# Will this change to a Trainium2 kernel pass its check?

The kernel runs 4 model parts in a row (falcon, t5enc, olmo, t5dec) on the 8 cores of one Trainium2 chip. It is written with Tile and Bass and kept as a source tree under src/, which a build step joins into one file. The check builds it, runs it in the instruction-level simulator with the race detector on, and compares the outputs with a reference. The source before the change passes.

## The change

~~~diff
--- a/src/olmo/layer.py
+++ b/src/olmo/layer.py
@@ -163,6 +163,7 @@
     def final_rows(self, begin_next, load_more):
         begin_next(0)
         own_sums(self, 0, 4)
+        begin_next(1)
         own_rows(self, 0)
         rows0 = self.tile("rows0", [P, CW])
         norm_and_add(self, 0, 0, rows0[:])
@@ -170,7 +171,7 @@
         load_more(self.ex.last_send)
         self.ex.settle("part")
         self.store(self.out[0:P, :], self.x_next)
-        begin_next(1)
+        begin_next(2)
         own_sums(self, 1, 2)
         own_rows(self, 1)
         fo = self.bank(3, [P, CW], F32, "fo")
--- a/src/olmo/plan.py
+++ b/src/olmo/plan.py
@@ -13,7 +13,7 @@
     "xT": 58, **{f"{name}{i}": 66 + 4 * i + n for n, name in enumerate(TABLES) for i in range(NT)},
     "wd0": 58, "wd1": 66, "wd2": 50, "wd3": 196,
     "grow": 87, "gm8": 88.5, "ang4": 89, "comb": 90, "rep8": 90.53125, "sel4": 90.78125,
-    "wo0": 91, "wo1": 81, "late": 96, "sums": 100,
+    "wo0": 91, "wo1": 81.75, "late": 96, "sums": 100,
     **{f"w{name}{n}": at + 4 * j for n, at in enumerate((116, 124, 132, 140, 96, 104)) for j, name in enumerate("gu")},
     "wg6": 148, "wu6": 156,
 }
--- a/src/schedule.py
+++ b/src/schedule.py
@@ -34,8 +34,8 @@
         with stage("t5enc.feed_forward"):
             x = t5enc.feed_forward(*olmo.early())
     with olmo.exchange(t5enc.late_landings(), LATE_SLOTS):
-        with stage("t5enc.late_hidden"):
-            t5enc.late_hidden(olmo.ex)
+        with stage("t5enc.late"):
+            t5enc.late(olmo.ex)
         with stage("olmo.qkv"):
             olmo.qkv(x)
         with stage("olmo.attention"):
--- a/src/t5dec/layer.py
+++ b/src/t5dec/layer.py
@@ -25,8 +25,9 @@
     def begin(self, part):
         if part == 0:
             attention_tiles(self)
-        memory_units(self, UNITS_A[part])
-        if part == 1:
+        if part < 2:
+            memory_units(self, UNITS_A[part])
+        else:
             gains(self, "g_a", [P, KD], "o (p k) -> o k p", 5)
     def exchange(self):
         landing_tiles(self)
--- a/src/t5dec/self_attention.py
+++ b/src/t5dec/self_attention.py
@@ -1,7 +1,7 @@
 from src.common.arena import flat
 from src.common.exchange import gather_slots
 from src.common.hw import ALU, BF, CW, D, F32, KD, P, half_rows
-from src.common.norms import column_to_rows, inv_sqrt, square_sums
+from src.common.norms import column_to_rows, inv_sqrt_on_act, square_sums
 from src.common.products import evacuate, onto_tokens, times_rows, transpose_gained
 from src.common.softmax import exponents, negated_row_max, open_with_mask
 from src.t5dec.config import EPS, HL, T
@@ -20,8 +20,8 @@
     banks = [st.bank(4 + part, [P, 8, T], BF, f"hps{part}") for part in range(2)]
     transpose_gained(st, banks, st.tile("hT", [P, KD, T]), st.x, st.g_a)
 def x_scales(st, ssq, bank):
-    rs, ms, scale = (st.tile(name, [P, 1], F32) for name in ("rs1", "rs1_ms", "scale1"))
-    inv_sqrt(st, rs[:], ssq[:], 1.0 / D, EPS, tmp=ms[:])
+    rs, scale = (st.tile(name, [P, 1], F32) for name in ("rs1", "scale1"))
+    inv_sqrt_on_act(st, rs[:], ssq[:], 1.0 / D, EPS)
     st.nc.vector.tensor_scalar(out=scale[:], in0=rs[:], scalar1=0.125, scalar2=None, op0=ALU.mult)
     ps = st.bank(bank, [P, T], name="rsb1_ps")
     column_to_rows(st, ps[:], [rs[:]], st.consts.identf[:], st.tile("rsb1", [P, T], F32)[:])
--- a/src/t5enc/config.py
+++ b/src/t5enc/config.py
@@ -32,8 +32,8 @@
     A8 M3 A9 N4 P10 Y3 P11 X1 M4 A10 A11 F0.0 N5 O2 O3 M5
 """
 FEED_FORWARD = """
-    F0.1 X2 F0.2 F0.3 X3 O4 O5 X4 F0.4 X5 I0 G1 G2 L1 G3 D0 D1 W0 L0 G4 W1 D2 D3 L2 W2 W3
+    F0.1 X2 F0.2 F0.3 X3 O4 O5 X4 F0.4 X5 I0 Z0 G1 Z1 G2 Z2 L1 G3 Z3 D0 D1 W0 L0 G4 W1
 """
-LATE_HIDDEN = "G5 L3"
+LATE = "Z4 D2 D3 L2 W2 W3 G5 Z5 L3"
 LATE_ROWS = ((4, 0, 256), (5, 0, 128), (5, 128, 256))
 
--- a/src/t5enc/ffn.py
+++ b/src/t5enc/ffn.py
@@ -47,7 +47,7 @@
 def group_of(i):
     return f"ffn{i % 2}"
 def send_hid(e, i):
-    if i in range(2, NT - 1):
+    if i in (2, 3):
         e.ex.settle(group_of(i))
     e.spread("hid", i, hid_view(e, i), e.hid[i % N_SEND][:], settle=group_of(i))
     e.nc.gpsimd.nop()
--- a/src/t5enc/layer.py
+++ b/src/t5enc/layer.py
@@ -10,13 +10,13 @@
 from src.common.softmax import exponents
 from src.t5enc.attention import attend, normalize, scores, send_mix, softmax, transpose_p
 from src.t5enc.config import (
-    ATTENTION, DH, FEED_FORWARD, HANDED, HAND_OVER, LATE_HIDDEN, LATE_ROWS, NF, NT, START,
+    ATTENTION, DH, FEED_FORWARD, HANDED, HAND_OVER, LATE, LATE_ROWS, NF, NT, START,
 )
 from src.t5enc.ffn import down, ffn_unit, ffn_up, send_hid, send_out, store_out
 from src.t5enc.oproj import ffn_columns, ffn_row, ffn_stats, project_o, residual_t, send_xy
 from src.t5enc.plan import (
-    LATE, O_BANK, PLAN, PT_BANKS, RINGS, SCRATCH, SLOTS, S_BANKS, ZONE, attention_tiles, bias_loads, down_loads,
-    exchange_tiles, first_tiles, gain_loads, hid_view, mix_view, out_view, qkv_loads, up_loads,
+    O_BANK, PLAN, PT_BANKS, RINGS, SCRATCH, SLOTS, S_BANKS, ZONE, attention_tiles, bias_loads, down_loads,
+    LATE_HID, exchange_tiles, first_tiles, gain_loads, hid_view, mix_view, out_view, qkv_loads, up_loads,
 )
 from src.t5enc.qkv import first_k, project_qk, project_v, row_broadcast, row_stats, scale_qk, transpose_x
 class Encoder(Layer):
@@ -66,19 +66,19 @@
         run(FEED_FORWARD, steps)
         return Handed([out_view(self, i) for i in range(HANDED)], own=self.own_rows)
     def late_landings(self):
-        return [hid_view(self, NT - 1), *(out_view(self, i) for i in LATE)]
-    def late_hidden(self, ex):
+        return [*(hid_view(self, i) for i in LATE_HID), *(out_view(self, i) for i in range(HANDED, NT))]
+    def late(self, ex):
         self.ex = ex
-        run(LATE_HIDDEN, self._feed_forward_steps())
+        run(LATE, self._feed_forward_steps())
     def late_rows(self, n, bank):
         i, lo, hi = LATE_ROWS[n]
         with self.nc.named_scope("t5enc.late_rows"):
             down(self, i, lo, hi, self.bank(bank))
             send_out(self, i, lo, hi)
         if n == len(LATE_ROWS) - 1:
-            let_sync_see(self, [hid_view(self, i) for i in LATE], one_by_one=True)
+            let_sync_see(self, [hid_view(self, i) for i in LATE_HID], one_by_one=True)
     def store_late_rows(self):
-        for i in LATE:
+        for i in LATE_HID:
             store_out(self, i)
     def _constants(self):
         nc = self.nc
@@ -149,7 +149,6 @@
                 ffn_stats(self, 1)
             if j == NF - 1:
                 self.first_hidden = later.pop()()
-                send_hid(self, i)
         def unit(i):
             ffn_row(self, i)
             ffn_unit(self, i)
@@ -157,7 +156,6 @@
                 ffn_stats(self, i + 1)
             if i == 2:
                 self.arrive("xy", NT - 1, [self.xy[NT - 1]], hold=True)
-            send_hid(self, i)
         def dn(i):
             down(self, i, 0, CW)
             send_out(self, i, 0, CW)
@@ -167,5 +165,8 @@
             if n == 2:
                 let_sync_see(self, [hid_view(self, i) for i in (2, 3)], one_by_one=True)
             self.load_next[n](self.ex.arrived.get(("out", 0)))
-        return {"F": up, "G": unit, "D": dn, "W": lambda i: store_out(self, i), "L": load, "I": load_down}
+        return {
+            "F": up, "G": unit, "Z": lambda i: send_hid(self, i), "D": dn, "W": lambda i: store_out(self, i), "L": load,
+            "I": load_down,
+        }
 
--- a/src/t5enc/plan.py
+++ b/src/t5enc/plan.py
@@ -31,9 +31,9 @@
 PB_O = SN_O + N_SN * T * 4
 PT_O = PB_O + N_PB * T * 2
 SCRATCH = PT_O + N_PT * T * 2
-LATE = (NT - 2, NT - 1)
-LATE_SLOTS = 1 + len(LATE) + 2
-SLOTS = 4 * NT + len(SSQ_GROUPS) + HANDED + 3 - 1 - len(LATE)
+LATE_HID = (NT - 2, NT - 1)
+LATE_SLOTS = len(LATE_HID) + NT - HANDED + 3
+SLOTS = 3 * NT - len(LATE_HID) + len(SSQ_GROUPS) + 2 * HANDED + 2
 def slots(landed):
     return flat(landed).rearrange("p (k t) -> p k t", t=P)
 def mix_view(e, i):
~~~

## Review

The diff moves the encoder's hid sends into separate Z steps, changes LATE_SLOTS and SLOTS, and renames LATE to LATE_HID. From the plan.py hunk: which exchange tiles, rings and slots does src/t5enc/plan.py define, and how many slots does each exchange now get?

~~~text
$ cat -n src/t5enc/plan.py | sed -n '1,80p'
1	from concourse import bass
2	from src.common.arena import KB, Plan, flat, view
3	from src.common.hw import CW, D, F32, KD, P
4	from src.common.stream import Load, by_partition, by_tile, in_cuts
5	from src.t5enc.config import DH, FC, HANDED, HEADS, NB, NF, NT, STRIP, T
6	N_SN, N_PB, N_PT = 2, 4, 8
7	N_XY = 3
8	N_GU = 3
9	N_SEND = 3
10	SSQ_GROUPS = ((0,), (1,), (2, 3), (4, 5))
11	N_OUT = 4
12	PLACES = {
13	    **{f"xy{i}": 32 + 4 * i for i in range(NT)},
14	    "w_k": 92, "w_q": 100, "w_v": 108, "w_d": 96, "ssq_in0": 92, "ssq_in1": 92.5, "ssq_in2": 93, "ssq_in3": 94,
15	    "zone": 116, "late_zone": 140.03125, "scratch": 164,
16	    "w_u": 0, "kt": 20, "qt": 23, "rb": 26, "xs": 29, "w_g": 56,
17	    **{f"bias{h}": 76 + 2.75 * h for h in range(HEADS)},
18	    "junk": 87, "mixq0": 87, "mixq1": 87.5, "mixt0": 88, "mixt1": 88.5,
19	    "xyp0": 89, "xyp1": 89.5, "xyp2": 90, "sq0": 90.5, "sq1": 91, "sq2": 91.5,
20	    "w_o": 188, "v": 196, "xres": 199.0625, "own_rows": 204.5,
21	    **{f"hid{n}": 76 + 1.25 * n for n in range(N_SEND)}, **{f"outp{n}": 79.75 + 0.5 * n for n in range(N_OUT)},
22	    **{f"gu{n}": 81.75 + 0.5 * n for n in range(N_GU)}, **{f"gl{n}": 83.25 + 0.25 * n for n in range(N_GU)},
23	    **{f"rb2_{n}": 84 + 0.5 * n for n in range(2)}, **{f"sst{n}": 95 + 0.5 * n for n in range(2)},
24	}
25	SHELVES = ((202.0625, 204.5),)
26	PLAN = Plan(PLACES, SHELVES)
27	RINGS = dict(start=(3, 4, 5, 6, 7, 0, 1, 2), attention=(3,), hand_over=(4, 5, 6, 7, 3), feed_forward=range(8))
28	PT_BANKS, O_BANK, S_BANKS = (0, 1), 2, (4, 6)
29	ZONE, LATE_ZONE, HID, XYRAW_O = 24 * KB + 32, 23 * KB, 10 * KB, 20 * KB
30	SN_O = OUT_O = 0
31	PB_O = SN_O + N_SN * T * 4
32	PT_O = PB_O + N_PB * T * 2
33	SCRATCH = PT_O + N_PT * T * 2
34	LATE = (NT - 2, NT - 1)
35	LATE_SLOTS = 1 + len(LATE) + 2
36	SLOTS = 4 * NT + len(SSQ_GROUPS) + HANDED + 3 - 1 - len(LATE)
37	def slots(landed):
38	    return flat(landed).rearrange("p (k t) -> p k t", t=P)
39	def mix_view(e, i):
40	    zone, at = (e.late_zone, HID * i) if i < 2 else (e.zone, 4 * KB * (i - 2))
41	    return view(zone, at, [8, 2 * P])
42	def xy_view(e, i):
43	    return e.xy[i][:].rearrange("p (r c) -> p r c", r=8)
44	def hid_view(e, i):
45	    return view(e.zone if i // 2 % 2 else e.late_zone, HID * (i % 2), [8, NF * P])
46	def out_view(e, i):
47	    return view(e.scratch, OUT_O + 4096 * i, [8, CW])
48	def ssq_group(i):
49	    return next(n for n, group in enumerate(SSQ_GROUPS) if i in group)
50	def ssq_view(e, i):
51	    n = ssq_group(i)
52	    view = e.ssq[n][:].rearrange("p (r k c) -> p r k c", r=8, c=32)
53	    return view[:, :, SSQ_GROUPS[n].index(i), :]
54	def first_tiles(e):
55	    e.w_qkv = e.tiles(("w_q", "w_k", "w_v"), [P, KD, CW])
56	    e.tile("g_a", [P, KD])
57	    e.tile("g_m", [P, 2])
58	def attention_tiles(e):
59	    e.make(dict(zone=[ZONE // 2], late_zone=[LATE_ZONE // 2], scratch=[SCRATCH // 2]))
60	    e.xt, e.xyraw = view(e.zone, 0, [KD, T]), view(e.late_zone, XYRAW_O, [2, T])
61	    e.bias = e.numbered("bias", HEADS, [P, STRIP])
62	    e.make(dict(
63	        junk=[D], xs=[NT, CW], qt=[2, T], kt=[2, T], v=[NT, HEADS, DH + 1], xres=[2, T], w_o=[KD, CW], w_g=[KD, FC],
64	        w_u=[KD, FC], flip=[P], split=[2 * NT], split2=[2 * NT],
65	    ))
66	    e.make(dict(
67	        rb=[T], g_af=[KD], ssx=[NT], rstd=[NT], ssq2=[8 * NT], rstd2=[NT], nmax=[2 * 2 * NT],
68	        rinv=[NT * HEADS],
69	    ), F32)
70	    e.ssqcol = e.numbered("ssqcol", 2, [P, 32])
71	    e.ssqrow = [e.tile(f"ssqrow{n}", [P, 32 * len(group)]) for n, group in enumerate(SSQ_GROUPS)]
72	def exchange_tiles(e):
73	    e.xy = e.numbered("xy", NT, [P, 16 * P])
74	    e.ssq = [e.tile(f"ssq_in{n}", [P, 8 * 32 * len(group)]) for n, group in enumerate(SSQ_GROUPS)]
75	    e.mixq, e.mixt = e.numbered("mixq", 2, [P, CW]), e.numbered("mixt", 2, [P, 2 * P])
76	    e.xyp, e.sq = e.numbered("xyp", N_XY, [P, 2 * P]), e.numbered("sq", N_XY, [P, 2 * P])
77	    e.tile("w_d", [P, 8 * NF, CW])
78	    e.gu, e.gl = e.numbered("gu", N_GU, [P, 2 * P]), e.numbered("gl", N_GU, [P, P])
79	    e.rb2 = e.numbered("rb2_", 2, [P, P], F32)
80	    e.hid, e.outp = e.numbered("hid", N_SEND, [P, NF * P]), e.numbered("outp", N_OUT, [P, CW])
~~~

src/t5enc/plan.py line 45 puts hid landings 0, 1, 4, 5 in late_zone and 2, 3 in zone, at parity times HID; the three hid send tiles lie from 76 (line 21). From the ffn.py hunk: what do send_hid, down, send_out and store_out wait for before they overwrite or read these?

~~~text
$ cat -n src/t5enc/ffn.py | sed -n '1,80p'
1	from src.common.arena import flat
2	from src.common.handover import rows_to_owners
3	from src.common.hw import CW, P, tokens
4	from src.common.order import let_sync_see
5	from src.common.products import accumulate, evacuate, gelu, onto_every, onto_tokens, times, times_rows
6	from src.common.sections import gated_section
7	from src.t5enc.config import HANDED, NF, NT
8	from src.t5enc.oproj import ffn_columns
9	from src.t5enc.plan import N_GU, N_OUT, N_SEND, hid_view, mix_view, out_view, slots, ssq_group, xy_view
10	from src.t5enc.qkv import two_halves
11	def hidden_products(e, i, j, bank):
12	    xy, halves = slots(xy_view(e, i)), two_halves(bank)
13	    for n, w in enumerate((e.w_g, e.w_u)):
14	        last = e.products(halves[:, n, :], onto_every(w, xy, NF, j))
15	    return last
16	def scale_hidden(e, i, j, bank):
17	    return times_rows(e, two_halves(e.gu[j % N_GU]), two_halves(bank), e.rb2[i % 2][:])
18	def gelu_tile(e, j):
19	    return gelu(e, e.gl[j % N_GU][:], e.gu[j % N_GU][:, 0:P])
20	def multiply(e, i, j):
21	    out = e.hid[i % N_SEND][:, tokens(j)]
22	    return times(e, out, e.gl[j % N_GU][:], e.gu[j % N_GU][:, P : 2 * P])
23	def ffn_up(e, i, j):
24	    bank = e.next_bank()
25	    hidden_products(e, i, j, bank)
26	    def activate():
27	        scale_hidden(e, i, j, bank)
28	        gelu_tile(e, j)
29	    return activate, lambda: multiply(e, i, j)
30	def ffn_unit(e, i):
31	    banks, rb2, s = [e.next_bank() for _ in range(NF)], e.rb2[i % 2], e.ffn_steps
32	    done = {
33	        s.at("products", NF): [e.w_g, e.w_u, e.xy[i]],
34	        s.at("scaled", NF): [*banks, rb2],
35	        s.at("gated", NF): [],
36	        s.at("multiplied", NF): [*e.gu, *e.gl, e.hid[i % N_SEND]],
37	    }
38	    hooks = {}
39	    if i + 1 < NT:
40	        done[s.at("multiplied", 2)] = [e.ssq[ssq_group(i + 1)], e.sst[(i + 1) % 2]]
41	        hooks[2] = lambda: ffn_columns(e, i + 1)
42	    gated_section(
43	        e, s, NF, done, products=lambda j: hidden_products(e, i, j, banks[j]),
44	        scale=lambda j: scale_hidden(e, i, j, banks[j]), gate=lambda j: gelu_tile(e, j),
45	        multiply=lambda j: multiply(e, i, j), buffers=N_GU, lag=1, hooks=hooks,
46	    )
47	def group_of(i):
48	    return f"ffn{i % 2}"
49	def send_hid(e, i):
50	    if i in range(2, NT - 1):
51	        e.ex.settle(group_of(i))
52	    e.spread("hid", i, hid_view(e, i), e.hid[i % N_SEND][:], settle=group_of(i))
53	    e.nc.gpsimd.nop()
54	    e.ex.covered(e.arrive("hid", i, [hid_view(e, i)]), ("hid", i))
55	    e.hid_ex[i] = e.ex
56	def down(e, i, lo, hi, bank=None):
57	    bank = bank or e.next_bank()
58	    for m in range(lo // P, hi // P):
59	        residual = [(e.xyraw[:, m, tokens(i)], e.consts.ident[:])]
60	        e.products(bank[:, tokens(m)], residual, first=m == lo // P, last=False, skip_group_check=True)
61	    hidden = onto_tokens(slots(hid_view(e, i)), e.w_d[:, :, lo:hi], range(8 * NF))
62	    covered = lambda product: e.hid_ex[i].covered(product, ("hid", i))
63	    accumulate(e, bank[:, lo:hi], hidden, first=False, each=covered, skip_group_check=True)
64	    evacuate(e, "act", e.outp[i % N_OUT][:, lo:hi], bank[:, lo:hi])
65	def send_out(e, i, lo, hi):
66	    src = e.outp[i % N_OUT][:, lo:hi]
67	    if i < HANDED:
68	        e.spread("out", i, out_view(e, i)[:, :, lo:hi], src, settle=group_of(i))
69	        rows_to_owners(e.ex, ("own", i), e.own_rows[:, i, :], src, settle=group_of(i))
70	        return
71	    e.ex.to_rank0(("rows", i), out_view(e, i), [(slice(lo, hi), src)], own=True, settle="rows", last=hi == CW)
72	def store_out(e, i):
73	    if i < HANDED:
74	        e.arrive("out", i, [out_view(e, i)], hold=True)
75	    e.store(e.out[i * P : (i + 1) * P, :], flat(out_view(e, i)))
76	    if i == NT - 1:
77	        return
78	    seen = [out_view(e, i)] + [hid_view(e, i)] * (i < HANDED)
79	    if i == 0:
80	        seen += [mix_view(e, n) for n in range(NT)] + [t[:] for t in (*e.xy, *e.ssq)]
~~~

The diff's send_hid calls ex.settle and e.spread with settle groups; both methods are defined outside ffn.py. From that call: how does src/common/exchange.py count landings, take slots, increment its semaphores and wait on them?

~~~text
$ cat -n src/common/exchange.py | sed -n '1,80p'
1	from contextlib import contextmanager
2	from concourse import bass
3	from src.common.arena import flat
4	from src.common.hw import ENG, N_CORES, WHOLE_CHIP
5	from src.common.routes import arms, engines_to, mask_of
6	COLUMNS = dict(repeat="R p f -> S p R f")
7	ROWS = dict(repeat="R p f -> S (R p) f")
8	SPREAD = dict(repeat="R (i j) f -> S (R i) (j f)", sizes={"i": 16, "j": 8})
9	TO_OWNERS = dict(rearrange="R (S t) c -> S (t R) c")
10	class Group:
11	    def __init__(self, slot):
12	        self.slot, self.due, self.sources = slot, [0] * N_CORES, [[] for _ in range(N_CORES)]
13	class Exchange:
14	    def __init__(self, tc, cc, number):
15	        self.tc, self.nc, self.cc, self.number = tc, tc.nc, cc, number
16	        self._free, self._slots, self._groups, self._due = iter(cc.sems), {}, {}, {}
17	        self.arrived = {}
18	    def slot(self, name):
19	        if name not in self._slots:
20	            self._slots[name] = next(self._free)
21	        return self._slots[name]
22	    def share(self, name, other):
23	        self._slots[name] = self._slots[other]
24	    def _owe(self, name, counts):
25	        due = self._due.setdefault(name, [0] * N_CORES)
26	        for rank, count in counts:
27	            due[rank] += count
28	    def _group(self, name):
29	        if name not in self._groups:
30	            self._groups[name] = Group(self.slot(("settle", name)))
31	        return self._groups[name]
32	    def _key(self, name):
33	        return f"sent{self.number}" + ("" if name is None else f".{name}")
34	    def covered(self, inst, name=None):
35	        reason = "the arrivals cover this core's own block"
36	        self.tc.declare_no_dep(inst.ins, group=self._key(name), reason=reason)
37	        return inst
38	    def broadcast(self, name, dst, src, *, settle=None, **pattern):
39	        group = self._group(settle) if settle else None
40	        count = self.cc.remote_dma_broadcast_einops(
41	            dst, src, remote_sem=self.slot(name), local_sem=group and group.slot, **pattern
42	        )
43	        self._owe(name, [(rank, count) for rank in range(N_CORES)])
44	        for rank in range(N_CORES) if group else ():
45	            group.due[rank] += self.nc.gpsimd.remote_dma_broadcast_local_sem_inc
46	            group.sources[rank].append(src)
47	        for key in (self._key(None), self._key(name)):
48	            self.tc.add_to_no_dep_group(key, self.cc.last_trigger.ins)
49	    def gather(self, name, dst, src, *, settle=None, **pattern):
50	        self.broadcast(name, dst, src, settle=settle, **pattern)
51	        self.arrive(name, [dst])
52	    def _post(self, arm, name, moves, group):
53	        to = [[(*arm.to(rank, engines), dst) for rank, dst in dsts] for engines, _, dsts in moves]
54	        local = group and group.slot
55	        if len(moves) == 1 and len(to[0]) == 1:
56	            (engines, src, _), [[(pnc, rid, dst)]] = moves[0], to
57	            return self.cc.remote_dma(
58	                dst, src, remote_sem=self.slot(name), local_sem=local, pid=pnc, routing_id=rid,
59	                dma_engine_mask=mask_of(engines),
60	            )
61	        return self.cc.remote_dma_fused(
62	            [
63	                bass.RemoteDMATransfer(
64	                    dma_engine_mask=mask_of(engines), srcs=[src],
65	                    dsts=[bass.Dst(dst, rid=rid, pnc=pnc, write_sem=self.slot(name).sem) for pnc, rid, dst in dsts],
66	                )
67	                for (engines, src, _), dsts in zip(moves, to)
68	            ],
69	            local_sem=local,
70	        )
71	    def send(self, name, plan, *, settle=None, apart=False):
72	        group = self._group(settle) if settle else None
73	        plans = [plan(rank) for rank in range(N_CORES)]
74	        for rank, moves in enumerate(plans):
75	            used = [e for lane, _, _ in moves for e in lane]
76	            assert len(used) == len({*used}), (rank, used)
77	            for lane, src, dsts in moves:
78	                self._owe(name, [(to, len(lane)) for to, _ in dsts])
79	                if group:
80	                    group.due[rank] += len(lane)
~~~

The slot accounting and the settle mechanism are unresolved, as the first half of src/common/exchange.py may not hold both. From the same call in the diff: what do settle and arrive do in the second half of src/common/exchange.py, and what do they wait on?

~~~text
$ cat -n src/common/exchange.py | sed -n '81,160p'
81	                    group.sources[rank].append(src)
82	        for arm in arms(self.tc):
83	            if plans[arm.rank]:
84	                sent = self._post(arm, name, plans[arm.rank], group)
85	                if apart:
86	                    self.tc.declare_no_dep(sent.ins, group=self._key(None), reason="it shares no bytes with them")
87	    def deliver(self, name, plan, tiles, **how):
88	        self.send(name, plan, **how)
89	        self.arrive(name, tiles)
90	    @property
91	    def last_send(self):
92	        return self.cc.last_trigger
93	    def arrive(self, name, tiles, *, rank=None, hold=False):
94	        due = self._due[name]
95	        if rank is None:
96	            assert len({*due}) == 1 and due[0], (name, due)
97	        count = due[rank or 0]
98	        marker = self.cc.wait_inc(self.slot(name), count, acquire=[t[:] for t in tiles], block_collective=hold)
99	        if rank is None:
100	            del self._due[name]
101	        self.arrived[name] = marker
102	        return marker
103	    def settle(self, name):
104	        group = self._groups[name]
105	        due, sources = group.due, group.sources
106	        group.due, group.sources = [0] * N_CORES, [[] for _ in range(N_CORES)]
107	        if len({*due}) == 1:
108	            every = []
109	            for ap in (ap for one in sources for ap in one):
110	                if not any(ap is one for one in every):
111	                    every.append(ap)
112	            if due[0]:
113	                self.cc.wait_inc(group.slot, due[0], acquire_for_writing=every, block_collective=True)
114	            return
115	        for arm in arms(self.tc):
116	            if due[arm.rank]:
117	                self.cc.wait_inc(
118	                    group.slot, due[arm.rank], acquire_for_writing=sources[arm.rank], block_collective=True
119	                )
120	    def to_rank0(
121	        self, name, tile, pieces, cuts=((0, N_CORES),), *, store=None, own=False, lanes=None, settle=None,
122	        engines=(ENG.Pool,), last=True,
123	    ):
124	        slot_of = {rank: (name, n) for n, (lo, hi) in enumerate(cuts) for rank in range(lo, hi)}
125	        lanes = lanes or [engines_to(rank, 0) for rank in range(N_CORES)]
126	        group = self._group(settle) if settle else None
127	        senders = range(0 if own else 1, N_CORES)
128	        for rank in senders:
129	            self._owe(slot_of[rank], [(0, len(pieces) * len(lanes[rank]))])
130	            for _, src in pieces if group else ():
131	                group.due[rank] += len(lanes[rank])
132	                group.sources[rank].append(src)
133	        for arm in arms(self.tc, engines):
134	            for cols, src in pieces if arm.rank in senders else ():
135	                move = (lanes[arm.rank], src, [(0, tile[:, arm.rank, cols])])
136	                self._post(arm, slot_of[arm.rank], [move], group)
137	            for n, (lo, hi) in enumerate(cuts) if arm.rank == 0 and last else ():
138	                if any(self._due.get((name, n), ())):
139	                    self.arrive((name, n), [tile[:, lo:hi, :]], rank=0)
140	                if store:
141	                    store(lo, hi)
142	        for n in range(len(cuts)) if last else ():
143	            self._due.pop((name, n), None)
144	    def close(self):
145	        for name in self._groups:
146	            self.settle(name)
147	        assert not self._due, f"never awaited: {self._due}"
148	        assert next(self._free, None) is None, "more slots than names"
149	@contextmanager
150	def opened(program, slots, landings):
151	    tc = program.tc
152	    program.blocks += 1
153	    with tc.collective(replica_groups=WHOLE_CHIP, sems=slots, shared_outs=[t[:] for t in landings]) as cc:
154	        ex = Exchange(tc, cc, program.blocks)
155	        yield ex
156	        ex.close()
157	def gather_slots(ex, name, dst, src, settle=None):
158	    ex.gather(name, flat(dst), flat(src), settle=settle, **SPREAD)
~~~

src/common/exchange.py takes one slot per name and per settle group (lines 18 to 31), and close asserts that there are no more slots than names (line 148). Another hazard is wo1 moved from 81 to 81.75 beside grow at 87. What sizes do the tiles in the olmo plan have?

~~~text
$ cat -n src/olmo/plan.py | sed -n '1,75p'
1	from src.common.arena import Plan, flat, view
2	from src.common.constants import mark, zero_one
3	from src.common.hw import ALU, CW, D, F32, KD, N_CORES, P
4	from src.common.stream import Load, by_tile, weight
5	from src.olmo.config import F, FT, H, NT, T, YW
6	TABLES = ("ca_q", "sa_q", "ca_k", "sa_k")
7	PLACES = {
8	    "w_q0": 20, "w_q1": 24, "w_k0": 28, "w_k1": 188, "w_v0": 192, "w_v1": 196,
9	    "prob0": 20, "prob1": 21, "qh0": 23, "kh0": 23.5, "qh1": 24, "kh1": 24.5,
10	    "x2T": 20, **{f"hT{m}": 28 + m / 2 for m in range(FT)}, "yn0": 188, "yn1": 192,
11	    **{f"part{i}_{n}": 188 + 4 * i + n for i in range(NT) for n in range(4)},
12	    "mix_all0": 32, "mix_all1": 36, "y_all0": 40, "y_all1": 44.125, "y_own0": 48.25, "y_own1": 48.78125, "ssq_all": 49.5,
13	    "xT": 58, **{f"{name}{i}": 66 + 4 * i + n for n, name in enumerate(TABLES) for i in range(NT)},
14	    "wd0": 58, "wd1": 66, "wd2": 50, "wd3": 196,
15	    "grow": 87, "gm8": 88.5, "ang4": 89, "comb": 90, "rep8": 90.53125, "sel4": 90.78125,
16	    "wo0": 91, "wo1": 81, "late": 96, "sums": 100,
17	    **{f"w{name}{n}": at + 4 * j for n, at in enumerate((116, 124, 132, 140, 96, 104)) for j, name in enumerate("gu")},
18	    "wg6": 148, "wu6": 156,
19	}
20	SHELVES = ((0, 20), (74, 76))
21	PLAN = Plan(PLACES, SHELVES)
22	BEHIND = {"y0": "ssq", "part0": "mix0", "part1": "mix1", "x": "ssq", ("rows", 1): "y1"}
23	SLOTS = 8
24	IN_FLIGHT = 4
25	GATE_UP_EARLY = 2
26	def name_slots(ex):
27	    for name in ("ssq", "mix0", "mix1", "y1"):
28	        ex.slot(name)
29	    for name, before in BEHIND.items():
30	        ex.share(name, before)
31	def landing_tiles(s):
32	    s.lands(s.tile("ssq_all", [4 * N_CORES, P], F32))
33	    s.mix_all = s.lands(*s.numbered("mix_all", NT, [P, N_CORES, H, P]))
34	    s.y_all = s.lands(*s.numbered("y_all", NT, [P, N_CORES, YW], F32))
35	    s.y_own = s.lands(*s.numbered("y_own", NT, [P, YW], F32))
36	    s.part_all0 = view(flat(s.y_all[0]), 0, [N_CORES, CW])
37	    s.part_all1 = [view(flat(s.y_all[1]), 1024 * n, [512]) for n in range(4)]
38	    s.x_next, s.rows1 = flat(s.mix_all[0]), flat(s.mix_all[1], keep=2)
39	def attention_tiles(s):
40	    s.make(dict(stat=[4], rsc=[4]), F32)
41	    s.make(dict(xT=[KD, T], qT=[H, T], kT=[H, T]))
42	    s.v, s.sm = s.numbered("v", NT, [P, CW]), s.numbered("sm", NT, [P, 8], F32)
43	    s.qr, s.kr = s.numbered("qr", NT, [P, CW], F32), s.numbered("kr", NT, [P, CW], F32)
44	def small_loads(s):
45	    ins = s.ins
46	    grow, ang = s.tile("grow", [1, 3, CW]), s.tile("ang4", [64, 2, 4, 64])
47	    rows = [Load(grow, ins[m][:].unsqueeze(0), grow[:, j, :]) for j, m in enumerate(("g_qn", "g_kn", "g_a2"))]
48	    rows.append(Load(s.tile("gm8", [8, CW]), ins["g_m2"].rearrange("(b c) -> b c", b=8)))
49	    angles = lambda m: ins[m].rearrange("(a b) e -> a b e", b=4)
50	    return rows + [Load(ang, angles(m), ang[:, j, :, :]) for j, m in enumerate(("cos", "sin"))]
51	def qkv_loads(s):
52	    s.w, loads = {}, []
53	    for m in ("w_q", "w_k", "w_v"):
54	        src, s.w[m] = s.ins[m].rearrange("(h p k) n -> h p k n", p=P, k=8), {}
55	        for h in range(2):
56	            t = s.tile(f"{m}{h}", [P, 8, CW])
57	            loads.append(Load(t, src[h]))
58	            s.w[m] |= {8 * h + k: t[:, k, :] for k in range(8)}
59	    return loads
60	def o_loads(s):
61	    return [weight(s, f"wo{n}", [P, KD // 2, CW], "w_o", by_tile, cut) for n, cut in enumerate((slice(0, 8), slice(8, 16)))]
62	def gate_up_loads(s):
63	    s.wgu, s.wgu_tile, loads = {}, {}, []
64	    views = [s.ins[m].rearrange("(r p i) n -> p r i n", p=P, i=2) for m in ("w_gate", "w_up")]
65	    cuts = (0, 1, 2, 3, 4, 5, 6, 8)
66	    for lo, hi in zip(cuts, cuts[1:]):
67	        for j in range(2):
68	            t = s.tile(f"w{'gu'[j]}{lo}", [P, hi - lo, 2, F])
69	            loads.append(Load(t, views[j][:, lo:hi, :, :]))
70	            for r in range(lo, hi):
71	                s.wgu[j, r], s.wgu_tile[j, r] = t[:, r - lo, :, :], t
72	    return loads
73	def down_loads(s):
74	    s.wd = s.numbered("wd", 4, [P, 2, D])
75	    src = by_tile(s.ins["w_down"][:, :])
~~~

From the layer.py hunks: which exchange landings, loads and step order does the encoder layer use?

~~~text
$ cat -n src/t5enc/layer.py | sed -n '22,101p'
22	class Encoder(Layer):
23	    def __init__(self, program, ins, out):
24	        super().__init__(program, ins, out, PLAN)
25	        self.ffn_steps = Steps(self.tc, "ffn", GATED)
26	    def use_banks(self, phase, tiles=None):
27	        tiles = tiles or {n: self.bank(n) for n in range(8) if n in RINGS[phase]}
28	        self.next_bank = Ring(tiles[n] for n in RINGS[phase]).next
29	    def spread(self, kind, i, dst, src, settle=None):
30	        self.ex.broadcast((kind, i), dst, src, settle=settle, **COLUMNS)
31	    def arrive(self, kind, i, tiles, hold=False):
32	        return self.ex.arrive((kind, i), tiles, hold=hold)
33	    def load_first(self):
34	        first_tiles(self)
35	        with self.nc.allow_non_contiguous_dma(reason="256 gains, 2 per partition"):
36	            self.stream(gain_loads(self), together=True, name="t5enc_gains")
37	        self.stream(qkv_loads(self), name="t5enc_qkv")
38	    def start(self, x):
39	        self.x = x.tiles
40	        attention_tiles(self)
41	        self.use_banks("start")
42	        self._constants()
43	        exponents(self, self.junk[:, 0:1], self.consts.ident[:, 0:1])
44	        self.stream([*bias_loads(self), *up_loads(self)], name="t5enc_up")
45	        run(START, self._start_steps())
46	        exchange_tiles(self)
47	        self._late_constants()
48	    def exchange(self):
49	        self.lands(*(mix_view(self, i) for i in range(2)))
50	        self.lands(self.zone[:, ZONE // 2 - 16 :], self.scratch[:, SCRATCH // 2 - 16 :])
51	        self.lands(*self.xy, *self.ssq, self.own_rows)
52	        return self.block(SLOTS)
53	    def attention(self):
54	        self.pt_bank, self.o_bank = [self.bank(n) for n in PT_BANKS], self.bank(O_BANK)
55	        self.use_banks("attention")
56	        self.s = [self.bank(n, (P, 1024)) for n in S_BANKS]
57	        run(ATTENTION, self._attention_steps())
58	    def feed_forward(self, *load_next):
59	        self.load_next, self.hid_ex = load_next, {}
60	        banks = [self.bank(n) for n in range(8)]
61	        self.pt_bank, self.o_bank = [banks[n] for n in PT_BANKS], banks[O_BANK]
62	        steps = self._attention_steps() | self._feed_forward_steps()
63	        self.use_banks("hand_over", banks)
64	        run(HAND_OVER, steps)
65	        self.use_banks("feed_forward", banks)
66	        run(FEED_FORWARD, steps)
67	        return Handed([out_view(self, i) for i in range(HANDED)], own=self.own_rows)
68	    def late_landings(self):
69	        return [hid_view(self, NT - 1), *(out_view(self, i) for i in LATE)]
70	    def late_hidden(self, ex):
71	        self.ex = ex
72	        run(LATE_HIDDEN, self._feed_forward_steps())
73	    def late_rows(self, n, bank):
74	        i, lo, hi = LATE_ROWS[n]
75	        with self.nc.named_scope("t5enc.late_rows"):
76	            down(self, i, lo, hi, self.bank(bank))
77	            send_out(self, i, lo, hi)
78	        if n == len(LATE_ROWS) - 1:
79	            let_sync_see(self, [hid_view(self, i) for i in LATE], one_by_one=True)
80	    def store_late_rows(self):
81	        for i in LATE:
82	            store_out(self, i)
83	    def _constants(self):
84	        nc = self.nc
85	        self.consts.make_late()
86	        for col in self.ssqcol:
87	            nc.vector.memset(col[:], 0.0)
88	        nc.vector.memset(self.v[:, :, :, DH : DH + 1], 1.0)
89	        nc.vector.tensor_copy(self.g_af[:], self.g_a[:])
90	    def _late_constants(self):
91	        nc = self.nc
92	        for i in range(NT):
93	            own_columns(self, "gpsimd", self.xs[:, i, :], self.x[i])
94	        for ssq in self.ssq:
95	            nc.gpsimd.memset(ssq[:], 0.0)
96	        zero_one(self, self.flip, base=1 - P, pattern=[[1, P]], step=1)
97	    def _start_steps(self):
98	        evacs, first = [], []
99	        def project_k(i):
100	            if i == 0:
101	                first.extend(self.next_bank() for _ in range(2))
~~~

The value of HANDED is not shown in the lines read so far, and inv_sqrt_on_act is not yet located. From the diff: where are HANDED, inv_sqrt_on_act, UNITS_A, begin_next and the settle keywords set or used across src?

~~~text
$ grep -rnE '^HANDED|HANDED =|HANDED, |def inv_sqrt|inv_sqrt_on_act|UNITS_A|begin_next|first_hidden|hid_ex|settle=|load_more|late_landings|late_hidden' src
src/schedule.py:36:    with olmo.exchange(t5enc.late_landings(), LATE_SLOTS):
src/schedule.py:37:        with stage("t5enc.late_hidden"):
src/schedule.py:38:            t5enc.late_hidden(olmo.ex)
src/schedule.py:50:            x = olmo.final_rows(begin_next=t5dec.begin, load_more=t5dec.load_more)
src/common/handover.py:8:def columns_to_all(ex, name, dst, src, settle=None):
src/common/handover.py:9:    ex.gather(name, dst, src, settle=settle, **COLUMNS)
src/common/handover.py:12:def rows_to_owners(ex, name, dst, src, settle=None):
src/common/handover.py:13:    ex.gather(name, dst, src, settle=settle, **TO_OWNERS)
src/common/exchange.py:38:    def broadcast(self, name, dst, src, *, settle=None, **pattern):
src/common/exchange.py:49:    def gather(self, name, dst, src, *, settle=None, **pattern):
src/common/exchange.py:50:        self.broadcast(name, dst, src, settle=settle, **pattern)
src/common/exchange.py:71:    def send(self, name, plan, *, settle=None, apart=False):
src/common/exchange.py:121:        self, name, tile, pieces, cuts=((0, N_CORES),), *, store=None, own=False, lanes=None, settle=None,
src/common/exchange.py:157:def gather_slots(ex, name, dst, src, settle=None):
src/common/exchange.py:158:    ex.gather(name, flat(dst), flat(src), settle=settle, **SPREAD)
src/common/norms.py:13:def inv_sqrt(layer, out, sums, scale, eps, *, tmp=None, engine=None):
src/common/norms.py:17:def inv_sqrt_on_act(layer, out, sums, scale, eps):
src/common/norms.py:28:def send_sums(layer, name, ps, row, landing, settle=None):
src/common/norms.py:30:    layer.ex.gather(name, landing[:], row[:], settle=settle, **ROWS)
src/t5dec/self_attention.py:108:    gather_slots(st.ex, "mix1", st.mix1_all, mix, settle="mix1")
src/t5dec/config.py:31:UNITS_A = ("T0", "K0")
src/t5dec/layer.py:7:    DOWN_AHEAD, DOWN_BEHIND, T, UNITS_A, UNITS_B, UNITS_C, WARM_K, WARM_MIX2, WARM_S, WARM_U2, WARM_V, half,
src/t5dec/layer.py:23:    def load_more(self, behind):
src/t5dec/layer.py:28:        memory_units(self, UNITS_A[part])
src/t5dec/memory.py:16:        st.ex.send(f"mem{n}", lambda rank: [(ALL_ENGINES, src, [(rank ^ 1, dst)])], settle="shared", apart=True)
src/olmo/layer.py:139:            self.ex.broadcast("yown", self.y_own[i][:], self.ys[i][:], settle="part", **TO_OWNERS)
src/olmo/layer.py:163:    def final_rows(self, begin_next, load_more):
src/olmo/layer.py:164:        begin_next(0)
src/olmo/layer.py:170:        load_more(self.ex.last_send)
src/olmo/layer.py:173:        begin_next(1)
src/olmo/final.py:3:from src.common.norms import inv_sqrt_on_act, square_sums
src/olmo/final.py:13:        s.ex.broadcast(name, s.part_all1[n][:, cols], part, settle="part", rearrange="R (S t) f -> S (R t) f")
src/olmo/final.py:17:        s.ex.broadcast(name, s.part_all0[b::8, :, :], block, settle="part", rearrange="R (S t) c -> S t R c")
src/olmo/final.py:32:    inv_sqrt_on_act(s, ss[:], s.own_ss[i][:], 1.0 / D, EPS)
src/olmo/final.py:41:    inv_sqrt_on_act(s, st[:, 1:2], tot[:], 1.0 / D, EPS)
src/olmo/attention.py:5:from src.common.norms import inv_sqrt_on_act, sums_over_ranks
src/olmo/attention.py:11:    inv_sqrt_on_act(s, s.rsc[:], ps[:], 1.0 / D, EPS)
src/olmo/attention.py:58:    s.ex.gather(f"mix{i}", flat(s.mix_all[i], keep=2), flat(mt), settle="part", **COLUMNS)
src/olmo/qkv.py:69:    send_sums(s, "ssq", ps, s.tile("statT", [4, P], F32), s.ssq_all, settle="part")
src/olmo/oproj.py:4:from src.common.norms import inv_sqrt_on_act, square_sums
(69 lines in all)
~~~

Those lines did not give HANDED; wo1 spans 8 blocks of CW (src/olmo/plan.py line 61). L2 now runs under the late exchange, so arrived.get(("out", 0)) in the diff reads another dictionary than the one W0 filled. From early, handed to feed_forward: what does the olmo layer do with that argument, and what does its exchange add?

~~~text
$ cat -n src/olmo/layer.py | sed -n '22,101p'
22	    project, project_rotate, rope_tables, rotate, send_statistics, spread_angles, spread_gains, sum_squares,
23	    transpose_x,
24	)
25	class Olmo(Layer):
26	    def __init__(self, program, ins, out):
27	        super().__init__(program, ins, out, PLAN)
28	        self.sc, self.pr, self.pn, self.pts, self.x2ps, self.yn = {}, {}, {}, {}, {}, {}
29	        self.gu, self.fs, self.own_ss, self.gu_fresh, self.ys = {}, {}, {}, set(), []
30	    def early(self):
31	        def attention(behind):
32	            self.stream(small_loads(self), together=True, name="olmo_small")
33	            self.stream(qkv_loads(self), behind=behind, name="olmo_qkv")
34	        def hidden(_):
35	            self.gate_up = gate_up_loads(self)
36	            self.stream(self.gate_up[:GATE_UP_EARLY], in_flight=IN_FLIGHT, name="olmo_gate_up")
37	        return attention, lambda _: make_matrices(self), hidden, lambda _: self.stream(o_loads(self), name="olmo_o")
38	    @contextmanager
39	    def exchange(self, also, slots):
40	        landing_tiles(self)
41	        self.lands(*also)
42	        with self.block(SLOTS + slots):
43	            name_slots(self.ex)
44	            yield
45	    def qkv(self, x):
46	        self.x, self.xown = x.tiles, x.own
47	        attention_tiles(self)
48	        self.nc.scalar.preload_act_table_set("natural_log_exp_and_others")
49	        transpose_x(self, 0, (4, 5, 6, 7))
50	        q0 = self.bank(0, [P, CW], F32, "q0")
51	        project(self, q0, "w_q", 0, range(0, 8))
52	        spread_angles(self, 3)
53	        spread_gains(self, 1)
54	        gain_rows(self, 7)
55	        transpose_x(self, 1, (4, 5, 6, 7))
56	        v = self.vps = [self.bank(4 + i, [P, CW], F32, f"v{i}") for i in range(NT)]
57	        project(self, q0, "w_q", 0, range(8, KD))
58	        sum_squares(self, q0, 0, 0)
59	        for i in range(NT):
60	            rope_tables(self, i, "q", self.gq)
61	            rope_tables(self, i, "k", self.gk)
62	        rotate(self, q0, "q", 0, self.qr[0])
63	        project_rotate(self, 1, 0, 2)
64	        project_rotate(self, 0, 1, 1)
65	        project_rotate(self, 1, 1, 3)
66	        project(self, v[0], "w_v", 0, range(0, 4))
67	        send_statistics(self, 6)
68	        project(self, v[0], "w_v", 0, range(4, KD))
69	        evacuate(self, "act", self.v[0][:], v[0][:])
70	    def attention(self, fill):
71	        fill(0, 7)
72	        qk_scales(self, 6)
73	        for i in range(NT):
74	            scale_keys(self, i)
75	        for i in range(NT):
76	            scale_queries(self, i)
77	        open_scores(self, 0, (2, 3))
78	        project(self, self.vps[1], "w_v", 1, range(0, 5))
79	        heads_T(self, self.kh0, self.kT, 0, 0, "dve")
80	        heads_T(self, self.qh0, self.qT, 0, 1, "act")
81	        heads_T(self, self.kh1, self.kT, 1, 4, "dve")
82	        heads_T(self, self.qh1, self.qT, 1, 7, "act")
83	        scores(self, 0)
84	        open_scores(self, 1, (6, 0))
85	        scores(self, 1)
86	        row_max(self, 0, 0)
87	        row_max(self, 0, 1)
88	        exponents(self, 0, 0)
89	        exponents(self, 0, 1)
90	        row_max(self, 1, 0)
91	        project(self, self.vps[1], "w_v", 1, range(5, 11))
92	        self.keep_warm(1, 1)
93	        normalize(self, 0, 0)
94	        normalize(self, 0, 1)
95	        exponents(self, 1, 0)
96	        row_max(self, 1, 1)
97	        exponents(self, 1, 1)
98	        probs_T(self, 0, (4, 1))
99	        mix_heads(self, 0, (2, 3))
100	        project(self, self.vps[1], "w_v", 1, range(11, KD))
101	        evacuate(self, "act", self.v[1][:], self.vps[1][:])
~~~

In src/olmo/layer.py only the attention entry (line 33) uses the argument; hidden and the o loads (34 to 37) discard it, so L2 in the late block loses no wait by a missing marker. Olmo adds 8 slots. From the final_rows hunk: which banks and tiles surround the second begin_next, now ahead of own_rows?

~~~text
$ cat -n src/olmo/layer.py | sed -n '118,197p'
118	        self.stream(loads, behind=self.ex.arrived["y0"], in_flight=IN_FLIGHT, name="olmo_down")
119	        x_part(self, 1, (4,), first=2)
120	        keep_warm_in(self, self.x2ps[1, 0][:], 3)
121	    def hidden(self, store_late, load_next):
122	        y_norm(self, 0)
123	        y_parts(self, 0)
124	        x_part(self, 1, (5,), first=3)
125	        store_late()
126	        early, late = range(0, 4), range(4, 8)
127	        gate_up_open(self, early)
128	        gate_up(self, early, range(0, 2), slice(0, P))
129	        y_norm(self, 1)
130	        y_parts(self, 1)
131	        gate_up(self, early, range(0, 2), slice(P, T))
132	        gate_up_open(self, late)
133	        gate_up(self, late, range(0, 2))
134	        gate_up(self, range(0, 8), range(2, 14))
135	        load_next()
136	        self.nc.scalar.preload_act_table_set("silu_and_others")
137	        finish_hidden(self, range(14, KD))
138	        for i in range(NT):
139	            self.ex.broadcast("yown", self.y_own[i][:], self.ys[i][:], settle="part", **TO_OWNERS)
140	        self.ex.arrive("yown", self.y_own, hold=True)
141	    def down_product(self):
142	        self.nc.scalar.preload_act_table_set("natural_log_exp_and_others")
143	        self.tile("late", [P, 4, CW], F32)
144	        self.part = [self.tiles([f"part{i}_{n}" for n in range(4)], [P, 512]) for i in range(NT)]
145	        down_late_last(self, 0, (0, 1, 2), (0, 1, 2))
146	        for n in range(4):
147	            if n == 3:
148	                down(self, 0, n, (n,))
149	            send_partials(self, 0, n, "part0")
150	        self.ex.arrive("part0", [self.part_all0])
151	        for n in range(2):
152	            down(self, 1, n, (5 + n,))
153	            send_partials(self, 1, n, "part1")
154	        down(self, 1, 2, (7, 2))
155	        send_partials(self, 1, 2, "part1")
156	        self.ex.arrive("part1", self.part_all1[:3])
157	        sums = add_partials(self)
158	        for part in range(2):
159	            down(self, 1, 3, (5, 3), part)
160	            send_partials(self, 1, 3, "part13", slice(part * CW, (part + 1) * CW))
161	        square_rows(self, sums, 0)
162	        self.ex.arrive("part13", self.part_all1[3:])
163	    def final_rows(self, begin_next, load_more):
164	        begin_next(0)
165	        own_sums(self, 0, 4)
166	        own_rows(self, 0)
167	        rows0 = self.tile("rows0", [P, CW])
168	        norm_and_add(self, 0, 0, rows0[:])
169	        rows_to_all(self.ex, "x", self.x_next, rows0[:])
170	        load_more(self.ex.last_send)
171	        self.ex.settle("part")
172	        self.store(self.out[0:P, :], self.x_next)
173	        begin_next(1)
174	        own_sums(self, 1, 2)
175	        own_rows(self, 1)
176	        fo = self.bank(3, [P, CW], F32, "fo")
177	        fold_partials(self, fo)
178	        square_rows(self, fo[:], 1)
179	        norm_and_add(self, 1, 4, self.rows1[:, 0, :])
180	        rows_to_rank0(self)
181	        return Handed([self.x_next], arrival=self.ex.arrived["x"])
~~~

From the t5dec hunk, begin calls memory_units for part 0 and part 1: which banks, tiles and loads do the units T0 and K0 use in src/t5dec/memory.py?

~~~text
$ cat -n src/t5dec/memory.py | sed -n '1,80p'
1	from src.common.hw import BF, KD, P, tokens
2	from src.common.order import run
3	from src.common.products import evacuate, onto_columns, onto_tokens
4	from src.common.routes import ALL_ENGINES
5	from src.t5dec.config import OWN_TILES
6	from src.t5dec.self_attention import gains, own_x_columns
7	def transpose_mem(st, n):
8	    memT, slots = st.memT[n], st.t[f"mem{n}"][:].rearrange("r (d k) -> r k d", k=KD)
9	    for part in range(2):
10	        ps, cut = st.bank(6 + part, [P, 8, P], BF, f"mps{n}{part}"), range(8 * part, 8 * part + 8)
11	        out, blocks = memT[:, cut.start : cut.stop, :], [slots[:, i, :] for i in cut]
12	        st.transpose(ps, out, blocks, (("dve", 0), ("act", 5)))
13	def share_tiles(st):
14	    for n in range(OWN_TILES):
15	        src, dst = st.memT[n][:], st.memT[OWN_TILES + n][:]
16	        st.ex.send(f"mem{n}", lambda rank: [(ALL_ENGINES, src, [(rank ^ 1, dst)])], settle="shared", apart=True)
17	    for n in range(OWN_TILES):
18	        st.ex.arrive(f"mem{n}", [st.memT[OWN_TILES + n]])
19	def k_unit(st, j):
20	    ps = st.bank("units", [P, 2, P], name=f"kps{j}")
21	    for part in range(2):
22	        for ct in range(2):
23	            pairs = onto_columns(st.wck, st.memT[j], ct, range(8 * part, 8 * part + 8))
24	            st.products(ps[:, ct, :], pairs, first=(part, ct) == (0, 0), last=(part, ct) == (1, 1))
25	    evacuate(st, "act", st.kT[:, :, tokens(j)], ps[:])
26	def v_unit(st, j, parts=(0, 1), bank="units", engine="act"):
27	    if 0 in parts:
28	        st.vps = st.bank(bank, [P, st.v.shape[2]], name=f"vps{j}")
29	    ks = range(0 if 0 in parts else KD // 2, KD if 1 in parts else KD // 2)
30	    pairs = onto_tokens(st.memT[j], st.wcv, ks)
31	    st.products(st.vps[:], pairs, first=0 in parts, last=1 in parts)
32	    if 1 in parts:
33	        evacuate(st, engine, st.v[:, j, :], st.vps[:])
34	def small_gains(st):
35	    gains(st, "g_c", [P, 2], "o (q k) -> o k q", 5)
36	    gains(st, "g_m", [P, 2], "o (q k) -> o k q", 4)
37	def memory_units(st, order):
38	    part = lambda n: lambda j: v_unit(st, j, (n,), 0, "dve")
39	    run(order, {
40	        "T": lambda j: transpose_mem(st, j),
41	        "K": lambda j: k_unit(st, j),
42	        "V": lambda j: v_unit(st, j),
43	        "v": part(0),
44	        "w": part(1),
45	        "*": lambda n: st.keep_warm(n, bank=0),
46	        "X": lambda _: own_x_columns(st),
47	        "G": lambda _: small_gains(st),
48	    })
~~~

K0 reads wck and memT and takes the bank named units (src/t5dec/memory.py 19 to 25), and the moved begin_next(1) now stands before load_more at src/olmo/layer.py line 170. From these names: where are wck, memT, the units bank, the g_a gains and HANDED set, and which banks does own_rows take?

~~~text
$ grep -rnE 'wck|"units"|units=|def load_more|memT = |kT = |rs1|scale1|^HANDED|HANDED =|, HANDED,.* = |UNITS_BANK|def own_sums|def own_rows|def norm_and_add|late_zone\b.*=|def gains|"g_a"' src
src/t5dec/self_attention.py:8:def gains(st, name, shape, pattern, bank):
src/t5dec/self_attention.py:23:    rs, ms, scale = (st.tile(name, [P, 1], F32) for name in ("rs1", "rs1_ms", "scale1"))
src/t5dec/self_attention.py:44:    evacuate(st, "act", st.tile("vs", [P, CW])[:], ps[:], gain=st.rs1[:])
src/t5dec/self_attention.py:68:    prob, scale = st.tile("ss_p", [P, HL, P]), st.scale1[:]
src/t5dec/layer.py:23:    def load_more(self, behind):
src/t5dec/layer.py:30:            gains(self, "g_a", [P, KD], "o (p k) -> o k p", 5)
src/t5dec/plan.py:6:    "wq": 104, "wk": 112, "wv": 120, "wck": 128,
src/t5dec/plan.py:19:PLAN = Plan(PLACES, SHELVES, dict(units=(1, 0)))
src/t5dec/plan.py:28:    st.memT = st.numbered("memT", RT, [P, KD, P])
src/t5dec/plan.py:43:    return row(st, "g_a", D) + memory(st, 0) + square(st, "wck") + square(st, "wq")
src/t5dec/memory.py:20:    ps = st.bank("units", [P, 2, P], name=f"kps{j}")
src/t5dec/memory.py:23:            pairs = onto_columns(st.wck, st.memT[j], ct, range(8 * part, 8 * part + 8))
src/t5dec/memory.py:26:def v_unit(st, j, parts=(0, 1), bank="units", engine="act"):
src/olmo/final.py:27:def own_sums(s, i, bank):
src/olmo/final.py:30:def own_rows(s, i):
src/olmo/final.py:38:def norm_and_add(s, i, bank, out):
src/falcon/config.py:12:HANDED = 3
src/falcon/constants.py:21:        return [Load(raw, src(name), raw[:, i, :]) for i, name in enumerate(("g_a", "b_a"))]
src/falcon/constants.py:24:    _put_vectors(k, ab, ("g_a", "b_a"), KD, c)
src/falcon/constants.py:30:        _put_vectors(k, own, ("g_a" + tag, "b_a" + tag), n, own_ready)
src/falcon/qkv.py:103:        return plan_turn(k, b, xn, normed, lambda d: h0[:, b, d, :], ("g_a", "b_a"), b + 0.5, ways)
src/falcon/qkv.py:114:        gains = ("g_a" + tag, "b_a" + tag)
src/t5enc/config.py:10:HANDED = 2
src/t5enc/plan.py:56:    e.tile("g_a", [P, KD])
src/t5enc/plan.py:59:    e.make(dict(zone=[ZONE // 2], late_zone=[LATE_ZONE // 2], scratch=[SCRATCH // 2]))
src/t5enc/plan.py:85:    return [Load(e.g_a, e.ins["g_a"][:].rearrange("(p j) -> p j", p=P)), Load(e.g_m, columns)]
~~~

The bodies of own_sums, own_rows and norm_and_add are still unread. From their calls at src/olmo/layer.py lines 165 to 180, imported from src/olmo/final.py by the grep's listing of that file: which banks and tiles do they hold while K0 now runs?

~~~text
$ cat -n src/olmo/final.py | sed -n '1,66p'
1	from src.common.arena import view
2	from src.common.hw import CW, D, ENG, F32, P
3	from src.common.norms import inv_sqrt_on_act, square_sums
4	from src.common.products import evacuate, plus, scaled_plus, times
5	from src.olmo.config import EPS, TOK, YC, YW
6	def gain_rows(s, bank):
7	    ps = s.bank(bank, [P, CW], F32, "gm")
8	    s.products(ps[:], [(s.rep8[:], s.gm8[:])])
9	    evacuate(s, "act", s.tile("gm", [P, CW])[:], ps[:])
10	def send_partials(s, i, n, name, cols=slice(0, 512)):
11	    part = s.part[i][n][:, cols]
12	    if i:
13	        s.ex.broadcast(name, s.part_all1[n][:, cols], part, settle="part", rearrange="R (S t) f -> S (R t) f")
14	        return
15	    for b in (2 * n, 2 * n + 1):
16	        block = part[:, (b - 2 * n) * CW : (b - 2 * n + 1) * CW]
17	        s.ex.broadcast(name, s.part_all0[b::8, :, :], block, settle="part", rearrange="R (S t) c -> S t R c")
18	def add_partials(s):
19	    half = s.tile("sums", [P, 4, CW], F32)
20	    plus(s, half[:], s.part_all0[:, 0:4, :], s.part_all0[:, 4:8, :])
21	    plus(s, half[:, 0:2, :], half[:, 0:2, :], half[:, 2:4, :])
22	    plus(s, half[:, 0, :], half[:, 0, :], half[:, 1, :])
23	    return half[:, 0, :]
24	def fold_partials(s, ps):
25	    blocks = lambda b: s.part_all1[b // 2][:, b % 2 * CW : (b % 2 + 1) * CW]
26	    s.products(ps[:], ((s.fold[:, 8 - b : 8 - b + P], blocks(b)) for b in range(8)))
27	def own_sums(s, i, bank):
28	    ps = s.own_ss[i] = s.bank(bank, [P, 1], F32, "oss")
29	    s.products(ps[:], ((s.blk[:], s.y_own[i][:, c : c + 1]) for c in range(YC, YW)))
30	def own_rows(s, i):
31	    y, ss = view(s.y_own[i], 0, [CW]), s.tile(f"oss{i}", [P, 1], F32)
32	    inv_sqrt_on_act(s, ss[:], s.own_ss[i][:], 1.0 / D, EPS)
33	    scaled_plus(s, s.late[:, i, :], y, ss[:], s.xown[:, i, :])
34	def square_rows(s, y, i):
35	    st = s.fs[i] = s.tile(f"fs{i}", [P, 2], F32)
36	    square_sums(s, st[:, 0:1], y, s.tile("junk", [P, CW])[:])
37	    times(s, s.late[:, 2 + i, :], y, s.gm[:])
38	def norm_and_add(s, i, bank, out):
39	    st, tot = s.fs[i], s.bank(bank, [P, 1], F32, "ft")
40	    s.products(tot[:], [(s.blk[:], st[:, 0:1])])
41	    inv_sqrt_on_act(s, st[:, 1:2], tot[:], 1.0 / D, EPS)
42	    scaled_plus(s, out, s.late[:, 2 + i, :], st[:, 1:2], s.late[:, i, :])
43	def rows_to_rank0(s):
44	    def store(lo, hi):
45	        at = P + lo * TOK
46	        dst = s.out[at : at + (hi - lo) * TOK, :].rearrange("(r t) (b c) -> (t b) r c", t=TOK, b=8)
47	        s.nc.sync.dma_start(dst, s.rows1[:, lo:hi, :])
48	    pieces, cuts = [(slice(0, CW), s.rows1[:, 0, :])], ((0, 1), (1, 4), (4, 8))
49	    s.ex.to_rank0("rows", s.rows1, pieces, cuts, store=store, engines=(ENG.Pool, ENG.SP))
~~~

The last lines put the units banks at 1 and 0 (src/t5dec/plan.py line 19), wck among early loads (line 43), and HANDED at 2; own_rows takes no bank itself. They did not show when wck is loaded relative to begin, nor the body of inv_sqrt_on_act. Does the check agree that the moves keep counts, memory and order intact?

## Verdict

1. The change moves Z4, D2, D3, W2 and W3 into the late block, delays hid sends, moves wo1, runs K0 earlier and takes rs1 from inv_sqrt_on_act.
2. Slots weigh most, since close demands no more slots than names (exchange.py line 148). With HANDED 2, the first block loses hid4, rows2, rows3 and settle rows: 30 - 4 = 26, the new SLOTS. The late block gains hid4, rows2, rows3 and settle ffn0: 5 + 4 = 9, the new LATE_SLOTS. Closed.
3. Send tiles: Z2 settles hid0 before G3 writes that tile; Z3 settles hid1 before G4. Closing the first block settles hid2 before G5 (exchange.py lines 144 to 146). Closed.
4. Landings: hid4 reuses hid0's bytes, which D0 reads in the first block. The late collective lists hid4 as a landing; that its opening orders the cores is likely, not read. L2 follows D3, so the gate loads over zone come after its readers in program order.
5. L2 meets no marker, but hidden discards it (olmo/layer.py line 34). Closed.
6. wo1 is 8 * 256 * 2 bytes, 4 KB: 81.75 to 85.75, below grow at 87 and above outp3, ending at 81.75. Closed.
7. K0 takes a units bank, 1 or 0; T0 takes 6 and 7, own_sums 4, norm_and_add 0. The load time of wck and the body of inv_sqrt_on_act stay open, likely harmless.
Most likely the check passes.

Forecast: passes.

## The check

~~~text
tile_stack_falcon_t5_olmo_t5dec_b.py: 49 modules, 3296 lines
Relative error of output 0 in the simulator: 4.741e-03
Relative error of output 1 in the simulator: 6.352e-03
Relative error of output 2 in the simulator: 7.200e-03
Relative error of output 3 in the simulator: 8.178e-03
1 passed
~~~

## What the pass rests on

The check passed with 4 outputs compared, so the slot counts fit and the open points did no harm. The settle condition (2, 3) in send_hid guards the reuse of the send tiles hid0 and hid1, the closing of the first block settles hid2, and late_landings lists the hid4 landing. From both: how does lib/concourse/tile.py define shared_outs, acquire_for_writing and the treatment of unsettled sources?

~~~text
$ grep -rnE 'shared_outs|acquire_for_writing|local_sem|no_dep_group' lib/concourse/tile.py
(library or docs, not printed)
~~~

From the lands calls in src/t5enc/layer.py lines 49 to 51 and src/olmo/layer.py line 41: what do lands and block do with the landing views in src/common?

~~~text
$ grep -rnE 'def lands|def block|landings|_lands|opened\(' src
src/main.py:6:    with opened(tc) as program:
src/schedule.py:36:    with olmo.exchange(t5enc.late_landings(), LATE_SLOTS):
src/common/exchange.py:150:def opened(program, slots, landings):
src/common/exchange.py:153:    with tc.collective(replica_groups=WHOLE_CHIP, sems=slots, shared_outs=[t[:] for t in landings]) as cc:
src/common/program.py:17:def opened(tc):
src/common/program.py:29:        self.ins, self.out, self.t, self.landings = ins, out, {}, []
src/common/program.py:47:    def lands(self, *tiles):
src/common/program.py:48:        self.landings += tiles
src/common/program.py:72:    def block(self, slots):
src/common/program.py:73:        landings, self.landings = self.landings, []
src/common/program.py:74:        with exchange.opened(self.program, slots, landings) as self.ex:
src/common/planner.py:128:    def opened(self):
src/falcon/mlp.py:31:            k.products(acc.opened()[:, f, :], ((w(d), k.h2[s][:, d // 4, d % 4, :]) for d in range(KD)))
src/falcon/mlp.py:45:    return k.products(acc.opened()[:, :width], pairs, first=f0 == 0, last=f0 + count == KF)
src/falcon/attention.py:57:            t = pts.opened()
src/falcon/qkv.py:34:        k.products(acc.opened()[:, f, :size], pairs, first=lo == 0, last=lo + step == KD)
src/falcon/qkv.py:67:        k.products(acc.opened()[:], pairs, first=lo == 0, last=lo + 4 == KD)
src/falcon/oproj.py:40:        k.products(acc.opened()[:], pairs, first=i == 0, last=i == 7)
src/t5enc/layer.py:68:    def late_landings(self):
src/t5enc/qkv.py:9:def blocks_of(bank, n=8):
~~~

The library file points at the class text from line 629 to 680 on local_sem and acquire_for_writing; the landings go to shared_outs through src/common/program.py lines 47, 72 to 74. From the grep's lines 629 and 644: what does Tile itself order when a core rewrites a broadcast's source with no settle?

~~~text
$ cat -n lib/concourse/tile.py | sed -n '600,668p'
(library or docs, not printed)
~~~

The class text shows that Tile tracks nothing about a send's completion once local_sem is named; the kernel itself must announce it with wait_inc and its sources. The settle at Z2 is that announcement for hid0. Does the race detector report the G3 writes when that one settle is taken away?

Under the changed order, hid0 is sent at Z0 and G3 rewrites its tile, as i % N_SEND is 0 for both. D0, which reads the landing of hid0, stands behind G3, so its wait cannot help. The settle of ffn0 at Z2 makes the writes of G3 wait for that broadcast's local increment. With local_sem the library tracks no completion, so without this settle the writes of G3 should reach hid[0] while the DMA may still read it, and the race detector should report it.

~~~diff
--- a/src/t5enc/ffn.py
+++ b/src/t5enc/ffn.py
@@ -47,7 +47,7 @@
 def group_of(i):
     return f"ffn{i % 2}"
 def send_hid(e, i):
-    if i in (2, 3):
+    if i == 3:
         e.ex.settle(group_of(i))
     e.spread("hid", i, hid_view(e, i), e.hid[i % N_SEND][:], settle=group_of(i))
     e.nc.gpsimd.nop()
~~~

The report should be a data race, RaceCondition from the race detector, between the broadcast of hid0 reading its source tile and a G3 multiply writing the same tile. The build should succeed, since close still settles ffn0 in full.

~~~text
tile_stack_falcon_t5_olmo_t5dec_b.py: 49 modules, 3296 lines
E   concourse.bass_interp.WorkerRaceCondition: Worker process crashed during simulation: 1 (exit code 1), 2 (exit code 1), 3 (exit code 1), 4 (exit code 1), 5 (exit code 1), 6 (exit code 1), 7 (exit code 1), 8 (exit code 1)
E   Worker 1 raised bass_rust.RaceCondition: Single-core race (core 0)
E   WRITE(hid0_13644) without proper synchronization with prior op READ(hid0_13644) that updates collective_16_88 to 48, but this WRITE only waited on collective_16_88 >= 32. The prior op reads the source of core 0's remote-DMA group 54: 4 of 8 directions arrived; core 0 semaphore 138: arrival value 68, this WRITE is ordered after 64; core 2 semaphore 138: arrival value 70, this WRITE is ordered after 64; core 7 semaphore 138: arrival value 70, this WRITE is ordered after 64; core 4 semaphore 138: arrival value 72, this WRITE is ordered after 64 (semaphore values counted in increments since the start of the program).
E   Prior Instruction I-14861 :  PL RemoteDMABroadcastHostgenTriggerAnt wait:S[collective_0_88]>=256 out=[dt.bfloat16@late_zone_13124_set:[[11776, 128], [1, 5120]]] in=[dt.bfloat16@hid0_13644_set:[[640, 128], [1, 640]]] contiguous_bytes=1280 remote_sem=138 remote_sem_name=collective_17_88 local_sem_update=SyncUpdate(sync_type='semaphore', id=137, ant_name='collective_16_88', update_mode='sem-add-imm', update_value=16, update_reg=None) src_stride_d=0 src_stride_i=262144 src_stride_j=0 dst_stride_s=1280 dst_stride_i=262144 dst_stride_j=0 dim_i=128 dim_j=1 dst_shared=False cce=0 cce_dtype=0 replica_group_size=8 port_peer_only=False  layer=timed_kernel/t5enc.feed_forward
E   Current Instruction I-15501 : DVE TensorTensor wait:S[collective_0_88]>=256 out=[dt.bfloat16@hid0_13644_set:[[640, 128], [1, 128]]] in=[dt.bfloat16@gl0_13639_set:[[128, 128], [1, 128]], dt.bfloat16@gu0_13636_set+128:[[256, 128], [1, 128]]] op=AluOpType.mult  update:S[ffn_multiplied]++1 layer=timed_kernel/t5enc.feed_forward
E   Prior READ AP: PhysicalAccessPattern(ap=[[640, 128], [1, 640]], offset=0, dtype=dt.bfloat16, dynamic_ap_info=None, memref='hid0_13644', memsetref='hid0_13644_set', shape_register=None, bass_ap=None)
E   Current WRITE AP: PhysicalAccessPattern(ap=[[640, 128], [1, 128]], offset=0, dtype=dt.bfloat16, dynamic_ap_info=None, memref='hid0_13644', memsetref='hid0_13644_set', shape_register=None, bass_ap=None)
E   Shadow view of prior READ:2451
E   Shadow view of current WRITE:1327
E   Prior Instruction Traceback:
E     File "test_sim_stack_falcon_t5_olmo_t5dec_b.py", line 1161, in test_tile_stack_falcon_t5_olmo_t5dec_b
E       _rtest()
E     File "test_sim_stack_falcon_t5_olmo_t5dec_b.py", line 867, in test_tile_stack_falcon_t5_olmo_t5dec_b
E       _ret = tile_stack_falcon_t5_olmo_t5dec_b_kernel(tc, ins, outs)
E     File "src/main.py:7, in tile_stack_falcon_t5_olmo_t5dec_b_kernel
E       schedule__run(program, ins, outs)
E     File "src/schedule.py:35, in schedule__run
E       x = t5enc.feed_forward(*olmo.early())
E     File "src/t5enc/layer.py:66, in feed_forward
E       common_order__run(t5enc_config__FEED_FORWARD, steps)
E     File "src/common/order.py:5, in common_order__run
E       steps[step[0]](*map(int, step[1:].split(".")))
E     File "src/t5enc/layer.py:169, in <lambda>
E       "F": up, "G": unit, "Z": lambda i: t5enc_ffn__send_hid(self, i), "D": dn, "W": lambda i: t5enc_ffn__store_out(self, i), "L": load,
E     File "src/t5enc/ffn.py:52, in t5enc_ffn__send_hid
E       e.spread("hid", i, t5enc_plan__hid_view(e, i), e.hid[i % t5enc_plan__N_SEND][:], settle=t5enc_ffn__group_of(i))
E     File "src/t5enc/layer.py:30, in spread
E       self.ex.broadcast((kind, i), dst, src, settle=settle, **common_exchange__COLUMNS)
E     File "src/common/exchange.py:40, in broadcast
E       count = self.cc.remote_dma_broadcast_einops(
E     File "concourse/tile.py", line 989, in remote_dma_broadcast_einops
E     File "concourse/bass.py", line 830, in remote_dma_broadcast_einops
E   Current Instruction Traceback:
E     File "test_sim_stack_falcon_t5_olmo_t5dec_b.py", line 1161, in test_tile_stack_falcon_t5_olmo_t5dec_b
E       _rtest()
E     File "test_sim_stack_falcon_t5_olmo_t5dec_b.py", line 867, in test_tile_stack_falcon_t5_olmo_t5dec_b
E       _ret = tile_stack_falcon_t5_olmo_t5dec_b_kernel(tc, ins, outs)
E     File "src/main.py:7, in tile_stack_falcon_t5_olmo_t5dec_b_kernel
...
E     File "src/common/products.py:59, in common_products__times
E       return layer.nc.vector.tensor_tensor(out=out, in0=a, in1=b, op=common_hw__ALU.mult)
E   caused by RuntimeError: in instruction I-15501: OpDebugInfo(OpDebugInfoData { op_name: None, tensorizer_id: None, filename: Some("tile_stack_falcon_t5_olmo_t5dec_b.py"), lineno: Some(493), bass_funcname: Some("common_products__times"), kernel_name: Some("test_tile_stack_falcon_t5_olmo_t5dec_b:timed_kernel/t5enc.feed_forward"), 
E   (The other workers' errors are in this exception's `raised`, and on stderr.)
1 failed
~~~

## Why

The hidden sends of src/t5enc/ffn.py take three hid tiles in turn, so G3 rewrites the tile that Z0 broadcasts. In the changed source send_hid settles group ffn0 at Z2, which the step list in src/t5enc/config.py puts before G3, and the check passed. With that settle removed, the race detector raised RaceCondition on hid0: a vector-engine multiply had waited only for collective_16_88 >= 32, while the broadcast's read brings it to 48. This bears out that one settle; the runs do not isolate the settle at Z3, the closing settle, the slot counts, the hid4 landing, the place of wo1, the earlier K0 or the new source of rs1. In these runs the kernel passed with the settle for hid0 ahead of the rewrite of its tile, and failed with a data race on that tile without it.

Read before the verdict: src/t5enc/plan.py:1-80, src/t5enc/ffn.py:1-80, src/common/exchange.py:1-80, src/common/exchange.py:81-160, src/olmo/plan.py:1-75, src/t5enc/layer.py:22-101, src/olmo/layer.py:22-101, src/olmo/layer.py:118-197, src/t5dec/memory.py:1-80, src/olmo/final.py:1-66.
